# Will this change to a Trainium2 kernel pass its check?

The kernel runs 3 model parts in a row (loftr, wavlm, wan) on the 8 cores of one Trainium2 chip. It is written with Tile and Bass and kept as a source tree under src/, which a build step joins into one file. The check builds it, runs it in the instruction-level simulator with the race detector on, and compares the outputs with a reference. The source before the change passes.

## The change

~~~diff
--- a/src/schedule.py
+++ b/src/schedule.py
@@ -39,39 +39,38 @@
     with s.block(h, "stream_loftr_o", gate=l["l_got"]):
         loftr_front.later_loads(s, l, ins, ("o", "mup"))
     loftr.queries(h, k, l)
-    with h.section("small_wavlm", [s.late]):
-        wavlm_loads.small_loads(h, s.late, nc.scalar, k, w, ins)
     loftr.prefix(h, k, l)
     exchange.scatter(tc, (l["l_pab"][:, :], l["l_pre"][:, :]), pattern=exchange.ROWS)
     loftr.inside(h, k, l)
     wan.mem_columns(h, k, n)
-    with h.section("small_wan", [s.late]):
-        wan_loads.vector_rows(h, s.late, nc.scalar, k["rows2"], ins)
-    with s.block(h, "stream_wavlm", gate=l["l_pab"]):
+    with s.block(h, "stream_wavlm", gate=l["l_pab"], small=s.late):
         loftr_front.later_loads(s, l, ins, ("mdown",))
+        wavlm_loads.bias_loads(s.late, nc.sync, w, ins)
         wavlm_loads.loads(s, w, ins, ("k", "v", "q"))
+        wavlm_loads.small_loads(h, s.late, nc.sync, k, w, ins)
+        wan_loads.vector_rows(h, s.late, nc.sync, k["rows2"], ins)
         wan_loads.slot_columns(h, s, n, ins)
     loftr.closing(h, k, l, n)
     with s.block(h, "stream_wavlm_o"):
         wavlm_loads.loads(s, w, ins, ("o",))
-    wavlm.vector_table(h, k, w)
-    wan.cond(h, k, n)
     wavlm.project(h, s, k, w, l["l_y"], l["l_y"][:, :, 0:NA])
     exchange.gather(tc, (flat(w["w_kg"]), flat3(w["w_ks"])), (w["w_vg"][:, :, :], w["w_vs"][:, :]))
     loftr.rows_out(h, k, l)
-    wan.keep_warm(h, k, 14)
+    wavlm.vector_table(h, k, w)
+    wan.keep_warm(h, k, 10)
     exchange.quiet_gather(
         tc, n["n_kv2g"][:, :, :, :, :].rearrange("p t a r c -> p (t a) r c"), flat(n["n_kvs2"], "p t a c -> p (t a) c"),
         "R p j c -> S p j R c", w["w_vg"][:, :, :])
-    wavlm.attention(h, s, k, w, l["l_y"], l["l_y"][:, :, 0:NA])
+    wavlm.attention(h, k, w, l["l_y"], l["l_y"][:, :, 0:NA])
     with s.block(h, "stream_mod", gate=w["w_vg"], small=s.late):
         wavlm_loads.ffn_loads(s, w, ins)
         wan_loads.mod_columns(s, n, ins, 0)
         wan_loads.mod_columns(s, n, ins, 1)
         wan_loads.late_small(h, s.late, nc.sync, n, ins)
     exchange.gather(tc, *((flat(w[f"w_xg{c}"]), flat3(w[f"w_nb{c}"])) for c in range(2)))
+    wan.cond(h, k, n)
     wan.modulation(h, k, n)
-    wan.cross_keys(h, k, n)
+    wan.rope_tables(h, k, n)
     exchange.gather(tc, (n["n_modg"][:, :].rearrange("p (r c) -> p r c", r=8), n["n_msend"][:, :]), stream="mod")
     exchange.quiet_gather(tc, y0_all[:, :, :], l["l_ynat"][:, :], "R p f -> S R p f", w["w_xg1"][:, :, :, :])
     with s.block(h, "stream_slots", gate=w["w_xg1"]):
@@ -79,44 +78,47 @@
     wavlm.feed_forward(h, k, w)
     exchange.scatter(tc, *((flat(w[f"w_parts{c}"]), flat(w[f"w_part{c}"])) for c in range(2)))
     wan.spread(h, k, n)
-    wan.fold(h, n, range(0, 6))
+    wan.fold(h, n, range(0, 3))
     wan.keep_warm(h, k, 8)
     with s.block(h, "stream_o", gate=w["w_parts1"]):
-        wan_loads.square(s, n, ins, "o", range(0, 2))
+        wan_loads.square(s, n, ins, "cq", range(3, 4))
     wavlm.finish(h, k, w)
     wan.input_norm(h, k, n, w)
     exchange.gather(tc, (flat(n["n_ng"]), flat3(n["n_wn"])))
-    wan.rope_tables(h, k, n)
+    wan.fold(h, n, range(3, 6))
+    wan.keep_warm(h, k, 12)
     with s.block(h, "stream_cq", gate=n["n_ng"]):
-        wan_loads.square(s, n, ins, "cq", range(3, 4))
-        wan_loads.square(s, n, ins, "o", range(2, 3))
-    wan.keep_warm(h, k, 8)
+        wan_loads.square(s, n, ins, "o", range(0, 2))
     wan.queries_keys(h, k, n)
     exchange.gather(tc, (n["n_sg"][:, :], n["n_srow"][:, :]), pattern="R p f -> S (R p) f")
     wan.values_rope(h, k, n)
     wan.keep_warm(h, k, 6, bank=5)
     with s.block(h, "stream_co", gate=n["n_sg"]):
-        wan_loads.square(s, n, ins, "o", range(3, 4))
-        wan_loads.square(s, n, ins, "co", range(0, 2))
+        wan_loads.square(s, n, ins, "o", range(2, 4))
+        wan_loads.square(s, n, ins, "co", range(0, 3))
     wan.self_attention(h, k, n)
     exchange.scatter(tc, (flat(n["n_recv"]), flat(n["n_send"])))
-    wan.keep_warm(h, k, 10)
+    wan.normal_keys(h, k, n)
+    wan.turn_keys(h, k, n)
+    wan.keep_warm(h, k, 3)
     wan.zeros(h, n)
     wavlm.rows_out(h, k, w)
     with s.block(h, "stream_last", gate=n["n_recv"]):
-        wan_loads.square(s, n, ins, "co", range(2, 4))
+        wan_loads.square(s, n, ins, "co", range(3, 4))
     wan.token_stages(h, k, n, w)
     with s.block(h, "stream_ffn"):
         wan_loads.feed_forward(s, n, ins)
     exchange.gather(tc, *((flat(n[f"n_hg{c}"]), flat3(n[f"n_h3{c}"])) for c in range(4)))
     exchange.quiet_gather(tc, y1_all[:, :, :], w["w_ynat"][:, :], "R p f -> S R p f", n["n_hg3"][:, :, :, :])
+    y0 = outs[0]
+    gate = nc.sync.keepalive_nop([nc.sync.lower_ap(n["n_hg3"][:, :, :, :])])
+    with tc.issue_after(gate.ins):
+        nc.sync.dma_start(out=y0[0:512, :].rearrange("(r p) f -> r p f", p=NA), in_=y0_all[:, 0:NA, :])
+        nc.sync.dma_start(out=y0[512:640, :].rearrange("(r p) f -> r p f", p=NB), in_=y0_all[:, NA:, :])
+        nc.sync.dma_start(out=outs[1][:, :].rearrange("(r p) f -> r p f", p=NA), in_=y1_all[:, :, :])
     wan.keep_warm(h, k, 10)
     wan.feed_forward(h, k, n)
     exchange.scatter(tc, *((flat(n[f"n_parts{c}"]), flat(n[f"n_part{c}"])) for c in range(4)))
-    y0 = outs[0]
-    nc.scalar.dma_start(out=y0[0:512, :].rearrange("(r p) f -> r p f", p=NA), in_=y0_all[:, 0:NA, :])
-    nc.scalar.dma_start(out=y0[512:640, :].rearrange("(r p) f -> r p f", p=NB), in_=y0_all[:, NA:, :])
-    nc.scalar.dma_start(out=outs[1][:, :].rearrange("(r p) f -> r p f", p=NA), in_=y1_all[:, :, :])
     wan.finish(h, k, n)
     exchange.gather(tc, (n["n_yall"][:, :, :], n["n_ynat"][:, :]))
     for half in range(2):
--- a/src/wan/crosskv.py
+++ b/src/wan/crosskv.py
@@ -34,29 +34,26 @@
         lane, copy = (act, nc.scalar.copy) if tt else (dve, nc.vector.tensor_copy)
         lane.wait(h.pe, counts[tt])
         lane.holds(t["n_kvs2"], at=lane.up(copy(t["n_kvs2"][:, tt, :, :], bank[:, 0:384].rearrange("p (a c) -> p a c", a=2))))
-def keys(h, k, t, banks):
+def _rows(t, tt):
+    return t["n_kv2g"][:, tt, 0, :, :].rearrange("p r c -> p (r c)")
+def normal_keys(h, k, t):
+    nc, act, dve = h.nc, h.act, h.dve
+    vecs = k["vecs2"]
+    nc.vector.tensor_tensor(t["n_gg"][:, :], vecs[:, G_CQ : G_CQ + 12], vecs[:, G_CK : G_CK + 12], ALU.mult)
+    for tt in range(2):
+        act.then(nc.scalar.activation(t["n_junk"][:, :], _rows(t, tt), ACT.Square, accum_out=t["n_r2"][:, tt : tt + 1]))
+    dve.wait(act, norms.rsqrt(h, t["n_r2"][:, :], t["n_r2"][:, :], 1.0 / D, EPS))
+    for tt in range(2):
+        ins = nc.vector.tensor_scalar(_rows(t, tt), _rows(t, tt), t["n_r2"][:, tt : tt + 1], None, ALU.mult)
+    dve.up(ins)
+def turn_keys(h, k, t, banks):
     nc, pe, act, dve = h.nc, h.pe, h.act, h.dve
-    vecs = k["vecs2"]
-    dve.up(nc.vector.tensor_tensor(t["n_gg"][:, :], vecs[:, G_CQ : G_CQ + 12], vecs[:, G_CK : G_CK + 12], ALU.mult))
-    gains = dve.n
-    for tt in range(2):
-        src = t["n_kv2g"][:, tt, 0, :, :].rearrange("p r c -> p (r c)")
-        act.then(nc.scalar.activation(t["n_junk"][:, :], src, ACT.Square, accum_out=t["n_r2"][:, tt : tt + 1]))
-    scale = norms.rsqrt(h, t["n_r2"][:, :], t["n_r2"][:, :], 1.0 / D, EPS)
-    dve.wait(act, scale)
-    for tt in range(2):
-        src = t["n_kv2g"][:, tt, 0, :, :].rearrange("p r c -> p (r c)")
-        ins = nc.vector.tensor_scalar(src, src, t["n_r2"][:, tt : tt + 1], None, ALU.mult)
-    pe.wait(dve, dve.up(ins))
-    act.wait(dve, gains)
-    free = {}
-    for b in range(3):
-        bank = banks[b]
+    for b, bank in enumerate(banks):
         view = bank[:, :].bitcast(BF16)
         for i in range(4):
             head = b * 4 + i
             for tt in range(2):
-                src = t["n_kv2g"][:, tt, 0, :, :].rearrange("p r c -> p (r c)")[:, head * 128 : head * 128 + 128]
+                src = _rows(t, tt)[:, head * 128 : head * 128 + 128]
                 ins = nc.tensor.transpose(view[:, i * 256 + tt * 128 : i * 256 + tt * 128 + 128], src, k["ident"][:, :])
         turned = pe.up(ins)
         lane = act if b % 2 else dve
--- a/src/wan/layer.py
+++ b/src/wan/layer.py
@@ -26,12 +26,17 @@
         h.pe.holds(*_names(t, "mem", "memT"), k["ident"], *h.bank[0:3])
         h.act.holds(t["n_memT"], h.bank[1])
         h.dve.holds(t["n_memT"], h.bank[0], h.bank[2])
-def cross_keys(h, k, t):
-    with h.section("wan_keys"):
-        crosskv.keys(h, k, t, h.bank[0:3])
+def normal_keys(h, k, t):
+    with h.section("wan_normal_keys"):
+        crosskv.normal_keys(h, k, t)
+        h.act.holds(*_names(t, "kv2g", "junk", "r2"))
+        h.dve.holds(*_names(t, "kv2g", "gg", "r2"), k["vecs2"])
+def turn_keys(h, k, t):
+    with h.section("wan_turn_keys"):
+        crosskv.turn_keys(h, k, t, h.bank[0:3])
         h.pe.holds(t["n_kv2g"], k["ident"], *h.bank[0:3])
-        h.act.holds(*_names(t, "kv2g", "junk", "r2", "gg", "k2T"), *h.bank[0:3])
-        h.dve.holds(*_names(t, "kv2g", "gg", "r2", "k2T"), k["vecs2"], *h.bank[0:3])
+        h.act.holds(*_names(t, "gg", "k2T"), h.bank[1])
+        h.dve.holds(*_names(t, "gg", "k2T"), h.bank[0], h.bank[2])
 def spread(h, k, t):
     with h.section("wan_spread"):
         mod.slot_bias(h, k, t, h.bank[5], mod.spread(h, t))
--- a/src/wavlm/attend.py
+++ b/src/wavlm/attend.py
@@ -2,14 +2,15 @@
 from src.common import attend
 from src.wavlm.config import N
 BF16 = mybir.dt.bfloat16
-def window_attention(h, s, k, t):
+def window_attention(h, k, t):
     nc, pe, act, dve = h.nc, h.pe, h.act, h.dve
     first = (h.me(nc.tensor) // 4) * 4
-    window = h.me(nc.sync) // 4
+    mine = h.me(nc.gpsimd) // 4
     vg = t["w_vg"][:, :, :].rearrange("p (w a b) f -> p w a b f", w=2, a=2)
     for b in range(2):
-        s.v.up(nc.sync.dma_start(out=t["w_vn"][b * 64 : b * 64 + 64, :, :], in_=vg[:, window, :, b, :]), 16)
-    s.v.holds(t["w_vn"], t["w_vg"])
+        ins = nc.gpsimd.tensor_copy(t["w_vn"][b * 64 : b * 64 + 64, :, :], vg[:, mine, :, b, :])
+    values = h.pool.up(ins)
+    h.pool.holds(t["w_vn"], t["w_vg"], at=values)
     def score(pair, out):
         nc.tensor.matmul(out, lhsT=k["flip"][:, :], rhs=t["w_pos"][:, pair, :], start=True, stop=False, skip_group_check=True)
         return nc.tensor.matmul(
@@ -19,7 +20,7 @@
     done = attend.weights(
         h, k, score=score, banks=h.bank[0:3], p=t["w_p"], pT=t["w_pT"], neg=t["w_neg"], total=t["w_sum"], turn_banks=h.bank[3:5],
     )
-    pe.wait(s.v, s.v.n)
+    pe.wait(h.pool, values)
     for part in range(2):
         bank = h.bank[part]
         pe.wait(*done[part])
--- a/src/wavlm/layer.py
+++ b/src/wavlm/layer.py
@@ -21,10 +21,10 @@
         h.nc.gpsimd.memset(k["rows2"][:, :], 0.0)
         h.pool.up(h.nc.gpsimd.memset(t["w_qbd"][:, :, :, :], 0.0))
         h.pool.holds(t["w_qbd"], k["rows2"])
-def attention(h, s, k, t, src, view):
-    with h.section("wavlm_attend", [s.v]):
+def attention(h, k, t, src, view):
+    with h.section("wavlm_attend"):
         used = [*h.bank[0:5], *h.bank[6:8]]
-        attend.window_attention(h, s, k, t)
+        attend.window_attention(h, k, t)
         close.project(h, k, t, view)
         h.table(GELU)
         h.pe.holds(*_names(t, "kg", "qbd", "pos", "p", "vn", "pT", "mixT", "wo", "bias", "x1b", "sq"), *used)
--- a/src/wavlm/qkv.py
+++ b/src/wavlm/qkv.py
@@ -9,13 +9,15 @@
 def ffn_loads(s, t, ins):
     for name in ("up", "down"):
         s.halves(("w", name), t["w_w" + name], ins["wavlm_w_" + name], parts=1)
+def bias_loads(lane, engine, t, ins):
+    for i, b in enumerate(("b_q", "b_k", "b_v", "b_o", "b_down")):
+        if b != "b_v":
+            lane.up(engine.dma_start(out=t["w_bias"][:, i, :], in_=ins["wavlm_" + b].rearrange("(n p) -> n p", p=128)), 16)
+    lane.up(engine.dma_start(out=t["w_bv"][0:1, :], in_=ins["wavlm_b_v"].unsqueeze(0)), 16)
+    lane.holds(t["w_bias"], t["w_bv"])
 def small_loads(h, lane, engine, k, t, ins):
     def up(dst, src):
         lane.up(engine.dma_start(out=dst, in_=src), 16)
-    for i, b in enumerate(("b_q", "b_k", "b_v", "b_o", "b_down")):
-        if b != "b_v":
-            up(t["w_bias"][:, i, :], ins["wavlm_" + b].rearrange("(n p) -> n p", p=128))
-    up(t["w_bv"][0:1, :], ins["wavlm_b_v"].unsqueeze(0))
     me = h.me(engine)
     pos = ins["wavlm_pos_bias"]
     for hh in range(2):
@@ -24,7 +26,7 @@
     for name, row in (("g_a", 0), ("b_a", 6), ("g_m", 12), ("b_m", 18), ("b_up", 24)):
         vec = ins["wavlm_" + name].rearrange("(n p) -> n p", p=128)
         up(k["rows2"][row : row + vec.shape[0], :], vec)
-    lane.holds(t["w_bias"], t["w_pos"], t["w_bv"], k["rows2"])
+    lane.holds(t["w_pos"], k["rows2"])
 def project(h, s, k, t, x):
     nc, pe, act, dve = h.nc, h.pe, h.act, h.dve
     def product(bank, name, row):
~~~

## Review

The diff moves wan.rope_tables, drops cross_keys, and calls normal_keys and turn_keys. The tiles they touch include n_junk, n_r2, n_gg, n_k2T, n_kv2g and the rope tables. Where are n_junk, n_r2, n_gg, n_k2T and n_kv2g placed, and which lines in src/ mention them?

~~~text
$ grep -rnE 'n_junk|n_r2\b|"junk"|"r2"|n_gg|"gg"|k2T|kv2g|"n_hg3"|n_hg3' src
src/wan/tokens.py:71:                out, lhsT=t["n_q2p"][:, pair, 2 * hh : 2 * hh + 2, :], rhs=t["n_k2T"][:, 2 * pair + hh, :],
src/wan/tokens.py:84:                v = t["n_kv2g"][:, rt, 1, :, :].rearrange("p r c -> p (r c)")
src/wan/layer.py:32:        h.pe.holds(t["n_kv2g"], k["ident"], *h.bank[0:3])
src/wan/layer.py:33:        h.act.holds(*_names(t, "kv2g", "junk", "r2", "gg", "k2T"), *h.bank[0:3])
src/wan/layer.py:34:        h.dve.holds(*_names(t, "kv2g", "gg", "r2", "k2T"), k["vecs2"], *h.bank[0:3])
src/wan/layer.py:94:        h.pe.holds(*_names(t, "mixB", "bias", "x2b", "sq", "q2p", "k2T", "p2", "pT2", "kv2g", "cmix", "wco0", "wco1", "wco2", "wco3", "x3b"))
src/wan/crosskv.py:40:    dve.up(nc.vector.tensor_tensor(t["n_gg"][:, :], vecs[:, G_CQ : G_CQ + 12], vecs[:, G_CK : G_CK + 12], ALU.mult))
src/wan/crosskv.py:43:        src = t["n_kv2g"][:, tt, 0, :, :].rearrange("p r c -> p (r c)")
src/wan/crosskv.py:44:        act.then(nc.scalar.activation(t["n_junk"][:, :], src, ACT.Square, accum_out=t["n_r2"][:, tt : tt + 1]))
src/wan/crosskv.py:45:    scale = norms.rsqrt(h, t["n_r2"][:, :], t["n_r2"][:, :], 1.0 / D, EPS)
src/wan/crosskv.py:48:        src = t["n_kv2g"][:, tt, 0, :, :].rearrange("p r c -> p (r c)")
src/wan/crosskv.py:49:        ins = nc.vector.tensor_scalar(src, src, t["n_r2"][:, tt : tt + 1], None, ALU.mult)
src/wan/crosskv.py:59:                src = t["n_kv2g"][:, tt, 0, :, :].rearrange("p r c -> p (r c)")[:, head * 128 : head * 128 + 128]
src/wan/crosskv.py:66:            out, src, g = t["n_k2T"][:, head, :], view[:, i * 256 : i * 256 + 256], t["n_gg"][:, head : head + 1]
src/wan/plan.py:17:    ("n_junk", [128, 1536], BF16, "W1", 66048),
src/wan/plan.py:18:    ("n_junk32", [128, 2, 3, 128], F32, "W2", 30720),
src/wan/plan.py:20:    ("n_kv2g", [128, 2, 2, 8, 192], BF16, "WM", 0),
src/wan/plan.py:21:    ("n_k2T", [128, 12, 256], BF16, "WM", 12288),
src/wan/plan.py:29:    ("n_gg", [128, 12], F32, "CK", 16224),
src/wan/plan.py:30:    ("n_r2", [128, 2], F32, "CK", 16288),
src/wan/mod.py:61:            tmp = t["n_junk32"][:, slot, :, :]
src/schedule.py:64:        tc, n["n_kv2g"][:, :, :, :, :].rearrange("p t a r c -> p (t a) r c"), flat(n["n_kvs2"], "p t a c -> p (t a) c"),
src/schedule.py:112:    exchange.quiet_gather(tc, y1_all[:, :, :], w["w_ynat"][:, :], "R p f -> S R p f", n["n_hg3"][:, :, :, :])
~~~

The grep placed n_junk in W1 at 66048, n_k2T in WM at 12288, n_gg and n_r2 in CK, all in src/wan/plan.py lines 17 to 30. Which other tiles of that file lie in those regions, and at which offsets do they overlap n_junk?

~~~text
$ cat -n src/wan/plan.py | sed -n '1,80p'
1	from src.common.arena import BF16, F32
2	ROWS = [
3	    ("n_wmod", [128, 12, 1152], BF16, "W1", 36864),
4	    *((f"n_wo{q}", [128, 3, 1536], BF16, "W1", 9216 * q) for q in range(4)),
5	    *((f"n_wcq{q}", [128, 3, 1536], BF16, "W1", 36864 + 9216 * q) for q in range(4)),
6	    *((f"n_wco{q}", [128, 3, 1536], BF16, "W2", 9216 * q) for q in range(4)),
7	    ("n_wup", [128, 12, 560], BF16, "W1", 0),
8	    ("n_wdown", [112, 5, 1536], BF16, "W1", 13440),
9	    *((f"n_hg{c}", [128, 8, 3, 64], BF16, "W1", 36864 + 3072 * c) for c in range(4)),
10	    *((f"n_part{c}", [128, 8, 3, 64], BF16, "W1", 49152 + 3072 * c) for c in range(4)),
11	    *((f"n_parts{c}", [128, 8, 3, 64], BF16, "W1", 61440 + 3072 * c) for c in range(4)),
12	    ("n_raw", [128, 12, 3, 256], BF16, "W1", 0),
13	    ("n_wckv", [128, 12, 384], BF16, "WM", 18432),
14	    ("n_wf", [128, 6, 6, 128], BF16, "WF", 0),
15	    ("n_mem", [128, 2, 1536], BF16, "W2", 36864),
16	    ("n_memT", [128, 12, 256], BF16, "W2", 27648),
17	    ("n_junk", [128, 1536], BF16, "W1", 66048),
18	    ("n_junk32", [128, 2, 3, 128], F32, "W2", 30720),
19	    ("n_kvs2", [128, 2, 2, 192], BF16, "AC", 31232),
20	    ("n_kv2g", [128, 2, 2, 8, 192], BF16, "WM", 0),
21	    ("n_k2T", [128, 12, 256], BF16, "WM", 12288),
22	    ("n_modg", [128, 72], F32, "CK", 15456),
23	    ("n_mods", [128, 72], F32, "CK", 15744),
24	    ("n_sc", [128, 12], BF16, "CK", 16032),
25	    ("n_mod0", [128, 12], BF16, "CK", 16064),
26	    ("n_bslot", [128, 8], F32, "CK", 16096),
27	    ("n_btmp", [128, 6], F32, "CK", 16320),
28	    ("n_msend", [128, 9], F32, "CK", 16160),
29	    ("n_gg", [128, 12], F32, "CK", 16224),
30	    ("n_r2", [128, 2], F32, "CK", 16288),
31	    ("n_bias", [12, 4, 128], BF16, "CK", 7264),
32	    ("n_bckv", [1, 384], BF16, "CK", 5152),
33	    ("n_wn", [128, 6, 64], BF16, "AC", 29888),
34	    ("n_ng", [128, 8, 6, 64], BF16, "W2", 18432),
35	    ("n_csn", [128, 12, 64], BF16, "W1", 64512),
36	    ("n_dup", [128, 12, 128], BF16, "W2", 24576),
37	    ("n_cs", [128, 2, 768], BF16, "WM", 24576),
38	    ("n_kq", [128, 1792], BF16, "AC", 0),
39	    ("n_rot", [128, 1792], BF16, "AC", 3584),
40	    ("n_sqr", [128, 2, 512], BF16, "AC", 7168),
41	    ("n_t1", [128, 2, 512], BF16, "AC", 9216),
42	    ("n_t2", [128, 2, 512], BF16, "AC", 33472),
43	    ("n_rk", [128, 512], F32, "AC", 11264),
44	    ("n_p", [128, 3, 512], BF16, "AC", 13312),
45	    ("n_v", [128, 4, 256], BF16, "AC", 16384),
46	    ("n_pT", [128, 4, 768], BF16, "WM", 18432),
47	    ("n_srow", [1, 1024], BF16, "AC", 25280),
48	    ("n_sg", [8, 1024], BF16, "AC", 31424),
49	    ("n_neg", [128, 6], F32, "AC", 23296),
50	    ("n_tot", [128, 6], F32, "AC", 23328),
51	    ("n_rq", [128, 6], F32, "AC", 23360),
52	    ("n_send", [128, 8, 2, 64], BF16, "AC", 18432),
53	    ("n_recv", [128, 8, 2, 64], BF16, "AC", 20480),
54	    ("n_mixB", [128, 4, 64], BF16, "AC", 22784),
55	    ("n_x2", [128, 12, 64], F32, "W2", 36864),
56	    ("n_x2b", [128, 12, 64], BF16, "W2", 39936),
57	    ("n_x3", [128, 12, 64], F32, "W2", 41472),
58	    ("n_x3b", [128, 12, 64], BF16, "W2", 44544),
59	    ("n_q2p", [128, 6, 4, 64], BF16, "AC", 0),
60	    ("n_p2", [128, 6, 256], BF16, "AC", 3072),
61	    ("n_pT2", [128, 12, 128], BF16, "AC", 6144),
62	    ("n_cmix", [128, 12, 64], BF16, "AC", 9216),
63	    ("n_c", [128, 12, 64], F32, "AC", 10752),
64	    ("n_sq", [128, 12, 64], BF16, "AC", 13824),
65	    ("n_n", [128, 12, 64], BF16, "AC", 15360),
66	    *((f"n_h3{c}", [128, 3, 64], BF16, "AC", 16896 + 384 * c) for c in range(4)),
67	    ("n_rs", [128, 64], F32, "AC", 22528),
68	    ("n_hid", [112, 5, 512], BF16, "WM", 18432),
69	    ("n_y", [128, 12, 64], BF16, "AC", 0),
70	    ("n_ynat", [128, 768], BF16, "AC", 3072),
71	    ("n_yall", [128, 8, 768], BF16, "WM", 0),
72	]
~~~

The table answers: n_junk covers W1 bytes 66048 to 69120 and n_wcq3 covers 64512 to 73728, so they share bytes; n_csn also starts at 64512. The changed order loads "cq" 3 before normal_keys writes n_junk. Which lines of src/wan/tokens.py, a file that the first grep printed for n_k2T, read the query weights?

~~~text
$ cat -n src/wan/tokens.py | sed -n '22,84p'
22	    return [lambda c=c: wait(c) for c in counts]
23	def output(h, k, t, y):
24	    nc, pe, act, dve = h.nc, h.pe, h.act, h.dve
25	    recv = t["n_recv"]
26	    pairs = recv[:, :, :, :].rearrange("p (j e) a n -> p j e a n", e=2)
27	    mixB = dve.up(nc.vector.tensor_tensor(t["n_mixB"][:, :, :], pairs[:, :, 0, 1, :], pairs[:, :, 1, 1, :], ALU.add))
28	    def mix(head):
29	        j, i = divmod(head, 3)
30	        return t["n_mixB"][:, j, :] if i == 1 else recv[:, 2 * j + i // 2, 0, :]
31	    done = matmul.square(
32	        h, banks=h.bank[2:4], w=quarters(t, "o"), x=mix, bias=t["n_bias"][:, 0, :], pick=k["pick64"],
33	        ready=[lambda: pe.wait(dve, mixB), lambda: None])
34	    pe.holds(*(t[f"n_wo{q}"] for q in range(4)), t["n_recv"], at=done[1])
35	    x2 = gated(h, t, banks=h.bank[2:4], done=done, gate=GATE1, base=lambda b: y, out="n_x2")
36	    counts = []
37	    for b in range(2):
38	        act.wait(dve, x2[b])
39	        counts.append(act.up(nc.scalar.copy(t["n_x2b"][:, 6 * b : 6 * b + 6, :], t["n_x2"][:, 6 * b : 6 * b + 6, :])))
40	    return counts
41	def queries(h, k, t, x2b):
42	    nc, pe, act, dve = h.nc, h.pe, h.act, h.dve
43	    banks = h.bank[5:7]
44	    done = matmul.square(
45	        h, banks=banks, w=quarters(t, "cq"), x=t["n_x2b"], bias=t["n_bias"][:, 1, :], pick=k["pick64"],
46	        ready=halves(lambda c: pe.wait(act, c), x2b))
47	    pe.holds(*(t[f"n_wcq{q}"] for q in range(4)), at=done[1])
48	    total = h.bank[7][:, 0:N]
49	    for b, bank in enumerate(banks):
50	        act.wait(pe, done[b])
51	        sq = act.up(nc.scalar.activation(t["n_sq"][:, 6 * b : 6 * b + 6, :], tiles(bank), ACT.Square))
52	        pe.wait(act, sq)
53	        for i in range(6):
54	            kk = 6 * b + i
55	            ins = nc.tensor.matmul(total, lhsT=k["ones"][:, :], rhs=t["n_sq"][:, kk, :], start=kk == 0, stop=kk == KT - 1)
56	    act.wait(pe, pe.up(ins))
57	    scale = norms.rsqrt(h, t["n_rs"][:, :], total, 1.0 / D, EPS, factor=math.log(SCALE))
58	    dve.wait(act, scale)
59	    rs = t["n_rs"][:, :].unsqueeze(1).unsqueeze(1).to_broadcast([128, 3, 2, N])
60	    for b, bank in enumerate(banks):
61	        out = t["n_q2p"][:, 3 * b : 3 * b + 3, 0:4:3, :]
62	        ins = nc.vector.tensor_tensor(out, bank[:, 0:384].rearrange("p (a e n) -> p a e n", e=2, n=N), rs, ALU.mult)
63	    return dve.up(ins)
64	def cross(h, k, t, q):
65	    have = []
66	    nc, pe, act, dve = h.nc, h.pe, h.act, h.dve
67	    pe.wait(dve, q)
68	    def score(pair, out):
69	        for hh in range(2):
70	            ins = nc.tensor.matmul(
71	                out, lhsT=t["n_q2p"][:, pair, 2 * hh : 2 * hh + 2, :], rhs=t["n_k2T"][:, 2 * pair + hh, :],
72	                start=hh == 0, stop=hh == 1, skip_group_check=True,
73	            )
74	        return ins
75	    done = attend.weights(
76	        h, k, score=score, banks=h.bank[0:3], p=t["n_p2"], pT=t["n_pT2"], neg=t["n_neg"], total=t["n_tot"], turn_banks=h.bank[3:5]
77	    )
78	    for part in range(2):
79	        bank = h.bank[part]
80	        pe.wait(*done[part])
81	        for i in range(6):
82	            head = part * 6 + i
83	            for rt in range(2):
84	                v = t["n_kv2g"][:, rt, 1, :, :].rearrange("p r c -> p (r c)")
~~~

The table also places n_csn, n_dup, n_cs and n_raw beside weights, and the diff moves rope_tables, fold and the "o" loads. Which lines of src/ read or write n_csn, n_dup and n_raw, and where is the arena class defined?

~~~text
$ grep -rnE 'csn|n_dup|"dup"|n_raw|"raw"|wcq|def slot_columns|class Arena|"W1"|arena\.|def square|def rope_tables|def fold|def keep_warm' src
src/wan/tokens.py:47:    pe.holds(*(t[f"n_wcq{q}"] for q in range(4)), at=done[1])
src/wan/layer.py:19:def keep_warm(h, k, count, bank=7):
src/wan/layer.py:38:        h.pe.holds(*_names(t, "raw", "mod0"), h.bank[5])
src/wan/layer.py:40:def fold(h, t, rows):
src/wan/layer.py:43:        h.act.holds(*_names(t, "raw", "mods", "junk32"))
src/wan/layer.py:44:        h.dve.holds(*_names(t, "raw", "mods", "wf", "junk32"))
src/wan/layer.py:45:def rope_tables(h, k, t):
src/wan/layer.py:48:        h.pe.holds(t["n_dup"], k["ident"], *h.bank[4:6])
src/wan/layer.py:50:        h.dve.holds(*_names(t, "csn", "dup", "cs"), h.bank[4])
src/wan/rope.py:6:    out = t["n_dup"][:, :, :].rearrange("p a (i u) -> p a i u", u=2)
src/wan/rope.py:7:    dup = dve.up(nc.vector.tensor_copy(out, t["n_csn"][:, :, :].unsqueeze(3).to_broadcast([128, 12, 64, 2])))
src/wan/rope.py:12:            ins = nc.tensor.transpose(view[:, i * 128 : i * 128 + 128], t["n_dup"][:, b * 6 + i, :], k["ident"][:, :])
src/wan/plan.py:3:    ("n_wmod", [128, 12, 1152], BF16, "W1", 36864),
src/wan/plan.py:4:    *((f"n_wo{q}", [128, 3, 1536], BF16, "W1", 9216 * q) for q in range(4)),
src/wan/plan.py:5:    *((f"n_wcq{q}", [128, 3, 1536], BF16, "W1", 36864 + 9216 * q) for q in range(4)),
src/wan/plan.py:7:    ("n_wup", [128, 12, 560], BF16, "W1", 0),
src/wan/plan.py:8:    ("n_wdown", [112, 5, 1536], BF16, "W1", 13440),
src/wan/plan.py:9:    *((f"n_hg{c}", [128, 8, 3, 64], BF16, "W1", 36864 + 3072 * c) for c in range(4)),
src/wan/plan.py:10:    *((f"n_part{c}", [128, 8, 3, 64], BF16, "W1", 49152 + 3072 * c) for c in range(4)),
src/wan/plan.py:11:    *((f"n_parts{c}", [128, 8, 3, 64], BF16, "W1", 61440 + 3072 * c) for c in range(4)),
src/wan/plan.py:12:    ("n_raw", [128, 12, 3, 256], BF16, "W1", 0),
src/wan/plan.py:17:    ("n_junk", [128, 1536], BF16, "W1", 66048),
src/wan/plan.py:35:    ("n_csn", [128, 12, 64], BF16, "W1", 64512),
src/wan/plan.py:36:    ("n_dup", [128, 12, 128], BF16, "W2", 24576),
src/wan/mod.py:36:                bank[:, i : i + 1], lhsT=t["n_raw"][:, kk, i // 2, (i % 2) * 128 : (i % 2) * 128 + 128],
src/wan/mod.py:51:def fold(h, t, rows):
src/wan/mod.py:59:            low = t["n_raw"][:, 6 + kk, :, bass.ds(at[0], 128)]
src/wan/mod.py:60:            top = t["n_raw"][:, kk, :, bass.ds(at[1], 128)]
src/wan/loads.py:33:def slot_columns(h, s, t, ins):
src/wan/loads.py:37:        s.load(t["n_raw"][:, :, i, :], weight_view(ins["wan_" + name])[:, :, bass.ds(first * 128, 256)], t["n_raw"])
src/wan/loads.py:38:def square(s, t, ins, name, parts):
src/wan/loads.py:55:        lane.up(engine.dma_start(out=t["n_csn"][:, i * 6 : i * 6 + 4, :], in_=src), 16)
src/wan/loads.py:56:        lane.up(engine.dma_start(out=t["n_csn"][:, i * 6 + 4 : i * 6 + 6, :], in_=src[:, bass.ds(half * 2, 2), :]), 16)
src/wan/loads.py:57:    lane.holds(t["n_bias"], t["n_csn"])
src/schedule.py:25:    k = arena.plan(consts.ROWS)
src/schedule.py:26:    l, w, n = arena.plan(loftr_plan.ROWS), arena.plan(wavlm_plan.ROWS), arena.plan(wan_plan.ROWS)
src/common/arena.py:11:class Arena:
src/common/ffn.py:42:def fold(h, k, *, parts, bias, banks):
src/common/matmul.py:38:def square(h, *, banks, w, x, bias, pick, ready, n=64):
src/loftr/plan.py:3:    ("l_wk", [128, 6, 768], BF16, "W1", 0),
(45 lines in all)
~~~

src/wan/tokens.py lines 44 to 47 read n_wcq0 to n_wcq3 in queries, so n_junk threatens n_wcq3 if normal_keys writes it between the "cq" 3 load and queries. n_csn is loaded at src/wan/loads.py lines 55 and 56; n_raw is read at src/wan/mod.py lines 36, 59 and 60. The grep points to the class in src/common/arena.py: does it give n_junk its own tile, or order overlapping tiles?

~~~text
$ cat -n src/common/arena.py | sed -n '1,60p'
1	from concourse import mybir
2	BF16, F32 = mybir.dt.bfloat16, mybir.dt.float32
3	SIZES = dict(W1=73728, W2=46080, WM=27648, WF=9216, CK=16384, AC=38912)
4	def region_starts():
5	    at, out = 0, {}
6	    for name, size in SIZES.items():
7	        out[name] = at
8	        at += size
9	    return out, at
10	STARTS, TOTAL = region_starts()
11	class Arena:
12	    def __init__(self, nc):
13	        self.nc = nc
14	        self.base = -(-nc.sbuf_base // 32) * 32
15	        self.fence = nc.alloc_sbuf_tensor("arena", [128, TOTAL], mybir.dt.uint8, align_bytes=32)
16	        self.placed = {}
17	    def place(self, name, shape, dtype, region, offset=0):
18	        size = mybir.dt.size(dtype)
19	        for n in shape[1:]:
20	            size *= n
21	        assert offset % 32 == 0 and offset + size <= SIZES[region], (name, offset, size, region)
22	        t = self.nc.alloc_sbuf_tensor_at(name, list(shape), dtype, offset=self.base + STARTS[region] + offset)
23	        self.placed[name] = t
24	        return t
25	    def plan(self, rows):
26	        return {name: self.place(name, shape, dtype, region, offset) for name, shape, dtype, region, offset in rows}
~~~

The grep printed the section functions in src/wan/layer.py, with n_raw, n_csn and n_dup holds at lines 38 to 50. Where in this file is queries called?

~~~text
$ cat -n src/wan/layer.py | sed -n '17,96p'
17	        h.pe.holds(*_names(t, "wmod", "sc"), h.bank[7])
18	        h.dve.holds(t["n_msend"], k["vecs2"], h.bank[7])
19	def keep_warm(h, k, count, bank=7):
20	    with h.section("warm"):
21	        warm(h, k, h.bank[bank], count)
22	        h.pe.holds(k["ident"], h.bank[bank])
23	def mem_columns(h, k, t):
24	    with h.section("wan_mem"):
25	        crosskv.turn_mem(h, k, t, h.bank[0:3])
26	        h.pe.holds(*_names(t, "mem", "memT"), k["ident"], *h.bank[0:3])
27	        h.act.holds(t["n_memT"], h.bank[1])
28	        h.dve.holds(t["n_memT"], h.bank[0], h.bank[2])
29	def cross_keys(h, k, t):
30	    with h.section("wan_keys"):
31	        crosskv.keys(h, k, t, h.bank[0:3])
32	        h.pe.holds(t["n_kv2g"], k["ident"], *h.bank[0:3])
33	        h.act.holds(*_names(t, "kv2g", "junk", "r2", "gg", "k2T"), *h.bank[0:3])
34	        h.dve.holds(*_names(t, "kv2g", "gg", "r2", "k2T"), k["vecs2"], *h.bank[0:3])
35	def spread(h, k, t):
36	    with h.section("wan_spread"):
37	        mod.slot_bias(h, k, t, h.bank[5], mod.spread(h, t))
38	        h.pe.holds(*_names(t, "raw", "mod0"), h.bank[5])
39	        h.dve.holds(*_names(t, "mod0", "modg", "mods", "bslot", "btmp"), k["vecs2"], k["percore"], h.bank[5])
40	def fold(h, t, rows):
41	    with h.section("wan_fold"):
42	        mod.fold(h, t, rows)
43	        h.act.holds(*_names(t, "raw", "mods", "junk32"))
44	        h.dve.holds(*_names(t, "raw", "mods", "wf", "junk32"))
45	def rope_tables(h, k, t):
46	    with h.section("wan_tables"):
47	        rope.tables(h, k, t, h.bank[4:6])
48	        h.pe.holds(t["n_dup"], k["ident"], *h.bank[4:6])
49	        h.act.holds(t["n_cs"], h.bank[5])
50	        h.dve.holds(*_names(t, "csn", "dup", "cs"), h.bank[4])
51	def input_norm(h, k, t, w):
52	    with h.section("wan_input"):
53	        close.input_norm(h, k, t, w, lambda i: None)
54	        h.pe.holds(w["w_y"], w["w_sq"], k["ones"], *h.bank[6:8])
55	        h.act.holds(w["w_c"], w["w_sq"], w["w_rs"], h.bank[7])
56	        h.dve.holds(w["w_y"], w["w_c"], w["w_rs"], t["n_wn"], *h.bank[6:8])
57	def queries_keys(h, k, t):
58	    with h.section("wan_qk"):
59	        qkv.project(h, k, t)
60	        h.pe.holds(*_names(t, "ng", "wf", "sqr"), k["cols"], *h.bank[0:6])
61	        h.act.holds(*_names(t, "sqr", "bslot"), *h.bank[0:6])
62	        h.dve.holds(*_names(t, "kq", "bslot"), k["vecs2"], *h.bank[0:6])
63	def values_rope(h, k, t):
64	    with h.section("wan_rope"):
65	        done = []
66	        for i, slot in enumerate((KA, KB, QA, QB)):
67	            done.append(rope.rotate(
68	                h, k, t, at=qkv.AT[slot], n=qkv.WIDTH[slot], bank=h.bank[i], buffer=i % 2, free=done[i - 2] if i > 1 else 0,
69	                table=512 if slot == QB else 0))
70	        qkv.values(h, t)
71	        h.pe.holds(*_names(t, "ng", "wf", "kq"), k["swap"], *h.bank[0:4], *h.bank[6:8])
72	        h.act.holds(t["n_v"], *h.bank[6:8])
73	        h.pool.holds(*_names(t, "kq", "cs", "t1"))
74	        h.dve.holds(*_names(t, "v", "cs", "t1", "t2", "rot"), *h.bank[0:4], *h.bank[6:8])
75	def self_attention(h, k, t):
76	    with h.section("wan_selfatt"):
77	        keys, rq = selfatt.scales(h, k, t)
78	        selfatt.attention(h, k, t, keys, rq)
79	        h.pe.holds(*_names(t, "sg", "rot", "p", "v", "pT"), k["ones"], k["ident"], *h.bank)
80	        h.act.holds(*_names(t, "rk", "rq", "p", "neg", "tot", "pT", "send", "bslot"), *h.bank)
81	        h.dve.holds(*_names(t, "rk", "rq", "rot", "p", "neg", "tot", "pT", "send", "bslot"), k["percore"], *h.bank)
82	def zeros(h, t):
83	    with h.section("wan_zeros"):
84	        h.pool.up(h.nc.gpsimd.memset(t["n_q2p"][:, :, 1:3, :], 0.0))
85	        h.pool.holds(t["n_q2p"])
86	def token_stages(h, k, t, w):
87	    with h.section("wan_tokens"):
88	        x2b = tokens.output(h, k, t, w["w_y"][:, :, :])
89	        q = tokens.queries(h, k, t, x2b)
90	        cmix = tokens.cross(h, k, t, q)
91	        x3b = tokens.cross_output(h, k, t, cmix)
92	        tokens.second_norm(h, k, t, x3b)
93	        h.table(GELU)
94	        h.pe.holds(*_names(t, "mixB", "bias", "x2b", "sq", "q2p", "k2T", "p2", "pT2", "kv2g", "cmix", "wco0", "wco1", "wco2", "wco3", "x3b"))
95	        h.pe.holds(k["pick64"], k["ones"], k["ident"], *h.bank)
96	        h.act.holds(*_names(t, "x2", "x2b", "sq", "rs", "p2", "neg", "tot", "pT2", "cmix", "x3", "x3b", "c", "n", "mods"), *h.bank)
~~~

The grep showed the tiles are made at src/schedule.py lines 25 and 26 through arena.plan. The hunks of the diff place normal_keys and the n_wcq3 load in this file. Which weight loads are issued before token_stages?

~~~text
$ cat -n src/schedule.py | sed -n '58,128p'
58	    wan.cond(h, k, n)
59	    wavlm.project(h, s, k, w, l["l_y"], l["l_y"][:, :, 0:NA])
60	    exchange.gather(tc, (flat(w["w_kg"]), flat3(w["w_ks"])), (w["w_vg"][:, :, :], w["w_vs"][:, :]))
61	    loftr.rows_out(h, k, l)
62	    wan.keep_warm(h, k, 14)
63	    exchange.quiet_gather(
64	        tc, n["n_kv2g"][:, :, :, :, :].rearrange("p t a r c -> p (t a) r c"), flat(n["n_kvs2"], "p t a c -> p (t a) c"),
65	        "R p j c -> S p j R c", w["w_vg"][:, :, :])
66	    wavlm.attention(h, s, k, w, l["l_y"], l["l_y"][:, :, 0:NA])
67	    with s.block(h, "stream_mod", gate=w["w_vg"], small=s.late):
68	        wavlm_loads.ffn_loads(s, w, ins)
69	        wan_loads.mod_columns(s, n, ins, 0)
70	        wan_loads.mod_columns(s, n, ins, 1)
71	        wan_loads.late_small(h, s.late, nc.sync, n, ins)
72	    exchange.gather(tc, *((flat(w[f"w_xg{c}"]), flat3(w[f"w_nb{c}"])) for c in range(2)))
73	    wan.modulation(h, k, n)
74	    wan.cross_keys(h, k, n)
75	    exchange.gather(tc, (n["n_modg"][:, :].rearrange("p (r c) -> p r c", r=8), n["n_msend"][:, :]), stream="mod")
76	    exchange.quiet_gather(tc, y0_all[:, :, :], l["l_ynat"][:, :], "R p f -> S R p f", w["w_xg1"][:, :, :, :])
77	    with s.block(h, "stream_slots", gate=w["w_xg1"]):
78	        wan_loads.square(s, n, ins, "cq", range(0, 3))
79	    wavlm.feed_forward(h, k, w)
80	    exchange.scatter(tc, *((flat(w[f"w_parts{c}"]), flat(w[f"w_part{c}"])) for c in range(2)))
81	    wan.spread(h, k, n)
82	    wan.fold(h, n, range(0, 6))
83	    wan.keep_warm(h, k, 8)
84	    with s.block(h, "stream_o", gate=w["w_parts1"]):
85	        wan_loads.square(s, n, ins, "o", range(0, 2))
86	    wavlm.finish(h, k, w)
87	    wan.input_norm(h, k, n, w)
88	    exchange.gather(tc, (flat(n["n_ng"]), flat3(n["n_wn"])))
89	    wan.rope_tables(h, k, n)
90	    with s.block(h, "stream_cq", gate=n["n_ng"]):
91	        wan_loads.square(s, n, ins, "cq", range(3, 4))
92	        wan_loads.square(s, n, ins, "o", range(2, 3))
93	    wan.keep_warm(h, k, 8)
94	    wan.queries_keys(h, k, n)
95	    exchange.gather(tc, (n["n_sg"][:, :], n["n_srow"][:, :]), pattern="R p f -> S (R p) f")
96	    wan.values_rope(h, k, n)
97	    wan.keep_warm(h, k, 6, bank=5)
98	    with s.block(h, "stream_co", gate=n["n_sg"]):
99	        wan_loads.square(s, n, ins, "o", range(3, 4))
100	        wan_loads.square(s, n, ins, "co", range(0, 2))
101	    wan.self_attention(h, k, n)
102	    exchange.scatter(tc, (flat(n["n_recv"]), flat(n["n_send"])))
103	    wan.keep_warm(h, k, 10)
104	    wan.zeros(h, n)
105	    wavlm.rows_out(h, k, w)
106	    with s.block(h, "stream_last", gate=n["n_recv"]):
107	        wan_loads.square(s, n, ins, "co", range(2, 4))
108	    wan.token_stages(h, k, n, w)
109	    with s.block(h, "stream_ffn"):
110	        wan_loads.feed_forward(s, n, ins)
111	    exchange.gather(tc, *((flat(n[f"n_hg{c}"]), flat3(n[f"n_h3{c}"])) for c in range(4)))
112	    exchange.quiet_gather(tc, y1_all[:, :, :], w["w_ynat"][:, :], "R p f -> S R p f", n["n_hg3"][:, :, :, :])
113	    wan.keep_warm(h, k, 10)
114	    wan.feed_forward(h, k, n)
115	    exchange.scatter(tc, *((flat(n[f"n_parts{c}"]), flat(n[f"n_part{c}"])) for c in range(4)))
116	    y0 = outs[0]
117	    nc.scalar.dma_start(out=y0[0:512, :].rearrange("(r p) f -> r p f", p=NA), in_=y0_all[:, 0:NA, :])
118	    nc.scalar.dma_start(out=y0[512:640, :].rearrange("(r p) f -> r p f", p=NB), in_=y0_all[:, NA:, :])
119	    nc.scalar.dma_start(out=outs[1][:, :].rearrange("(r p) f -> r p f", p=NA), in_=y1_all[:, :, :])
120	    wan.finish(h, k, n)
121	    exchange.gather(tc, (n["n_yall"][:, :, :], n["n_ynat"][:, :]))
122	    for half in range(2):
123	        dst = outs[2][:, half * 768 : half * 768 + 768].rearrange("(r p) f -> p r f", p=NA)
124	        (nc.sync, nc.scalar)[half].dma_start(out=dst, in_=n["n_yall"][half * 64 : half * 64 + 64, :, :])
~~~

src/wan/layer.py line 89 calls queries inside token_stages, which the diff keeps after normal_keys. src/common/arena.py line 22 places n_junk as a separate tensor at its fixed offset, so those bytes really overlap n_wcq3. What in lib/concourse checks whether a read meets bytes written through another tensor?

~~~text
$ grep -rnE '[Uu]ninit|stale|overwritten|another tensor|owner|last_writer|alloc_sbuf_tensor_at|keepalive_nop' lib/concourse
(library or docs, not printed)
~~~

The n_wcq3 load stands in an s.block, and normal_keys and queries run in an h.section with lane holds; the diff also uses s.block with small for moved small loads and tc.issue_after for the output stores. In which lines of src/ are s.block, h.section and the lane holds defined?

~~~text
$ grep -rnE 'def (section|holds|block|load|up|wait|then|halves|issue_after|quarters)\b|issue_after|keepalive_nop|alloc_sbuf_tensor_at|s\.late|self\.late|self\.v\b' src
src/wan/tokens.py:9:def quarters(t, name):
src/wan/tokens.py:21:def halves(wait, counts):
src/wan/loads.py:8:    def up(dst, src):
src/wavlm/qkv.py:13:    def up(dst, src):
src/schedule.py:24:    s.small, s.rows, s.late, s.v = (Lane(tc, None, n) for n in ("small", "rows", "late", "v"))
src/schedule.py:33:    with s.block(h, "stream_loftr", small=s.late):
src/schedule.py:36:        wan_loads.bias_rows(s.late, nc.sync, n, ins)
src/schedule.py:42:    with h.section("small_wavlm", [s.late]):
src/schedule.py:43:        wavlm_loads.small_loads(h, s.late, nc.scalar, k, w, ins)
src/schedule.py:48:    with h.section("small_wan", [s.late]):
src/schedule.py:49:        wan_loads.vector_rows(h, s.late, nc.scalar, k["rows2"], ins)
src/schedule.py:67:    with s.block(h, "stream_mod", gate=w["w_vg"], small=s.late):
src/schedule.py:71:        wan_loads.late_small(h, s.late, nc.sync, n, ins)
src/common/arena.py:22:        t = self.nc.alloc_sbuf_tensor_at(name, list(shape), dtype, offset=self.base + STARTS[region] + offset)
src/common/stream.py:11:    def block(self, h, name, gate=None, small=None):
src/common/stream.py:15:                h.sp.up(sp.keepalive_nop([sp.lower_ap(gate[:])]))
src/common/stream.py:18:    def load(self, dst, src, holds, engine=None):
src/common/stream.py:27:    def halves(self, key, dst, w, parts=2):
src/common/lanes.py:6:    def up(self, ins, by=1):
src/common/lanes.py:10:    def then(self, ins):
src/common/lanes.py:13:    def wait(self, lane, count):
src/common/lanes.py:16:    def holds(self, *tensors, at=None):
src/common/lanes.py:37:    def section(self, name, extra=()):
src/common/ffn.py:4:def up(h, *, x, w, bias, hid, tiles, rows, banks):
src/common/exchange.py:14:    gate = pool.keepalive_nop([pool.lower_ap(after)])
src/common/exchange.py:15:    with tc.issue_after(gate.ins):
src/loftr/front.py:64:    def wait(tile, kk):
src/build.py:158:def load(name):
~~~

The library grep named a switch for uninitialized reads in timeline_sim.py line 176; how an overlapping tensor is treated stayed open. The src grep points holds to src/common/lanes.py line 16 and section to line 37. What does a hold register for n_junk and n_wcq3?

~~~text
$ cat -n src/common/lanes.py | sed -n '1,75p'
1	from contextlib import contextmanager
2	LN_EXP, GELU = "natural_log_exp_and_others", "gelu_apprx_tanh_and_others"
3	class Lane:
4	    def __init__(self, tc, engine, name):
5	        self.e, self.sem, self.n, self.held = engine, tc.alloc_semaphore(name), 0, []
6	    def up(self, ins, by=1):
7	        ins.then_inc(self.sem, by)
8	        self.n += by
9	        return self.n
10	    def then(self, ins):
11	        self.wait(self, self.up(ins))
12	        return self.n
13	    def wait(self, lane, count):
14	        if count:
15	            self.e.wait_ge(lane.sem, count)
16	    def holds(self, *tensors, at=None):
17	        self.held.append((at, [t[:] for t in tensors]))
18	class Hands:
19	    def __init__(self, tc):
20	        self.tc, self.nc = tc, tc.nc
21	        nc = tc.nc
22	        self.pe, self.act, self.dve, self.pool = (
23	            Lane(tc, e, n) for e, n in ((nc.tensor, "pe"), (nc.scalar, "act"), (nc.vector, "dve"), (nc.gpsimd, "pool"))
24	        )
25	        self.sp = Lane(tc, nc.sync, "sp")
26	        self.lanes = [self.pe, self.act, self.dve, self.pool, self.sp]
27	        self._me = {}
28	        self.bank = [nc.alloc_psum_tensor(f"bank{i}", [128, 512]) for i in range(8)]
29	    def me(self, engine):
30	        key = str(engine.engine)
31	        if key not in self._me:
32	            self._me[key] = engine.partition_id()
33	        return self._me[key]
34	    def table(self, name):
35	        self.nc.scalar.preload_act_table_set(name)
36	    @contextmanager
37	    def section(self, name, extra=()):
38	        done = {}
39	        lanes = [*self.lanes, *extra]
40	        for lane in lanes:
41	            lane.n, lane.held = 0, []
42	        with self.tc.tile_critical(name=name, done=done):
43	            yield
44	            for lane in lanes:
45	                assert lane.n or not lane.held, f"{name}: {lane.sem} holds tensors but never counts"
46	                if lane.n:
47	                    done[(lane.sem, lane.n)] = []
48	                for at, tensors in lane.held:
49	                    done.setdefault((lane.sem, at or lane.n), []).extend(tensors)
~~~

The outcome of reading n_wcq3 after n_junk was written turns on the simulator's read check, whose switch check_uninitialized_reads the earlier library grep named. Which lines in bass_interp.py and the stubs track what tensor wrote each byte?

~~~text
$ grep -rnE 'check_uninitialized_reads|now another|belongs to|other tensor|different tensor|overlapping tensor|class .*Uninit|StaleRead|clobber' lib/concourse
(library or docs, not printed)
~~~

The stub bass_interp_rust.pyi near line 462 showed a read check that is on by default and, when on, raises if the bytes read are unwritten or were last written through another tensor. In lanes.py, holds (lines 16 and 17) and section (lines 37 to 49) list held tensors under semaphore counts in done, and nothing there restores overwritten bytes. The src grep points to src/common/stream.py lines 11 to 27: how do the gated block and its loads hold n_wcq3?

~~~text
$ cat -n src/common/stream.py | sed -n '1,45p'
1	from contextlib import contextmanager
2	from src.common.lanes import Lane
3	RING = 12
4	class Stream:
5	    def __init__(self, tc):
6	        self.tc = tc
7	        self.ring = [Lane(tc, tc.nc.sync, f"ring{i}") for i in range(RING)]
8	        self.turn = 0
9	        self.at = {}
10	    @contextmanager
11	    def block(self, h, name, gate=None, small=None):
12	        with h.section(name, [*self.ring, *([small] if small else [])]):
13	            if gate is not None:
14	                sp = self.tc.nc.sync
15	                h.sp.up(sp.keepalive_nop([sp.lower_ap(gate[:])]))
16	                h.sp.holds(gate)
17	            yield
18	    def load(self, dst, src, holds, engine=None):
19	        lane = self.ring[self.turn % RING]
20	        self.turn += 1
21	        engine = engine or self.tc.nc.sync
22	        if lane.n:
23	            engine.wait_ge(lane.sem, lane.n)
24	        lane.up(engine.dma_start(out=dst, in_=src), 16)
25	        lane.holds(holds, at=lane.n)
26	        return lane, lane.n
27	    def halves(self, key, dst, w, parts=2):
28	        src = weight_view(w)
29	        kt = src.shape[1]
30	        for i in range(parts):
31	            rows = slice(i * kt // parts, (i + 1) * kt // parts)
32	            self.at[(*key, i)] = self.load(dst[:, rows, :], src[:, rows, :], dst)
33	def weight_view(w):
34	    return w.rearrange("(k p) n -> p k n", p=128)
~~~

The block and loads in src/common/stream.py lines 12 to 25 hold n_wcq3 per ring count and gate the issue; nothing there protects its bytes after the load. The moved small loads, Pool copy and output stores stay open. Does the run stop on the read of n_wcq3 after n_junk was written?

## Verdict

1. The change loads "cq" 3 in stream_o and moves the key normalisation from before the query weights' loads (src/schedule.py line 74, then lines 78 and 91) to after self_attention.
2. src/wan/plan.py line 5 puts n_wcq3 at W1 36864 + 9216 * 3 = 64512; its size is 3 * 1536 * 2 = 9216, so it ends at 73728. Line 17 puts n_junk at 66048 with 1536 * 2 = 3072 bytes, ending at 69120. n_junk lies inside n_wcq3.
3. Before, the Act squares wrote n_junk (src/wan/crosskv.py line 44) ahead of the n_wcq3 load, which then replaced the scratch bytes.
4. Now normal_keys writes n_junk after that load. token_stages calls queries (src/wan/layer.py line 89), which reads n_wcq0 to n_wcq3 (src/wan/tokens.py lines 44 to 47). No load of n_wcq3 follows in between in the changed order.
5. The holds and section in src/common/lanes.py lines 16 to 49 list tensors under semaphore counts and restore no bytes. Tile likely orders load, write and read, so likely no race. With its read check on, as by default, the simulator raises on bytes last written through another tensor (bass_interp_rust.pyi line 462).
6. n_csn (64512 to 66048) is also under n_wcq3, but rope_tables moved ahead of the load. fold 3 to 5 stays ahead of the "o" 0 and 1 loads over n_raw.
7. Open: the small loads on sync, the Pool copy of w_vn, the early output stores; weighed as less likely.

Forecast: bad read.

## The check

~~~text
tile_stack_loftr_wavlm_wan.py: 37 modules, 1911 lines
E   concourse.bass_interp.WorkerFailure: Worker process crashed during simulation: 1 (exit code 1), 2 (exit code 1), 3 (exit code 1), 4 (exit code 1), 5 (exit code 1), 6 (exit code 1), 7 (exit code 1), 8 (exit code 1)
E   Worker 1 raised RuntimeError: Attempt to read data for sbuf tensor timed_kernel/n_wcq3_192 (id: 105) accessed memory that's potentially conflicting with
E     - timed_kernel/n_junk_216 (debug: Some(OpDebugInfo(OpDebugInfoData { op_name: None, tensorizer_id: None, filename: Some("tile_stack_loftr_wavlm_wan.py"), lineno: Some(25), bass_funcname: Some("common_arena__Arena.place"), kernel_name: Some("test_tile_stack_loftr_wavlm_wan:timed_kernel"), 
E    [len(self.mem_ids) = 186]
E   caused by RuntimeError: in instruction I-2597: OpDebugInfo(OpDebugInfoData { op_name: None, tensorizer_id: None, filename: Some("tile_stack_loftr_wavlm_wan.py"), lineno: Some(222), bass_funcname: Some("common_matmul__weight_cols"), kernel_name: Some("test_tile_stack_loftr_wavlm_wan:timed_kernel"), 
E   (The other workers' errors are in this exception's `raised`, and on stderr.)
1 failed
~~~

## Finding the cause

The run answered yes: I-2597 read n_wcq3 and met bytes of n_junk, from common_matmul weight_cols. n_junk needs 3072 bytes that nothing live holds between normal_keys and token_stages. Which tiles of every plan lie in WM, W2 and WF, so that a free place can be chosen?

~~~text
$ grep -rnE '"(WM|W2|WF)", ' src
src/wan/plan.py:6:    *((f"n_wco{q}", [128, 3, 1536], BF16, "W2", 9216 * q) for q in range(4)),
src/wan/plan.py:13:    ("n_wckv", [128, 12, 384], BF16, "WM", 18432),
src/wan/plan.py:14:    ("n_wf", [128, 6, 6, 128], BF16, "WF", 0),
src/wan/plan.py:15:    ("n_mem", [128, 2, 1536], BF16, "W2", 36864),
src/wan/plan.py:16:    ("n_memT", [128, 12, 256], BF16, "W2", 27648),
src/wan/plan.py:18:    ("n_junk32", [128, 2, 3, 128], F32, "W2", 30720),
src/wan/plan.py:20:    ("n_kv2g", [128, 2, 2, 8, 192], BF16, "WM", 0),
src/wan/plan.py:21:    ("n_k2T", [128, 12, 256], BF16, "WM", 12288),
src/wan/plan.py:34:    ("n_ng", [128, 8, 6, 64], BF16, "W2", 18432),
src/wan/plan.py:36:    ("n_dup", [128, 12, 128], BF16, "W2", 24576),
src/wan/plan.py:37:    ("n_cs", [128, 2, 768], BF16, "WM", 24576),
src/wan/plan.py:46:    ("n_pT", [128, 4, 768], BF16, "WM", 18432),
src/wan/plan.py:55:    ("n_x2", [128, 12, 64], F32, "W2", 36864),
src/wan/plan.py:56:    ("n_x2b", [128, 12, 64], BF16, "W2", 39936),
src/wan/plan.py:57:    ("n_x3", [128, 12, 64], F32, "W2", 41472),
src/wan/plan.py:58:    ("n_x3b", [128, 12, 64], BF16, "W2", 44544),
src/wan/plan.py:68:    ("n_hid", [112, 5, 512], BF16, "WM", 18432),
src/wan/plan.py:71:    ("n_yall", [128, 8, 768], BF16, "WM", 0),
src/wavlm/plan.py:3:    ("w_wk", [128, 6, 768], BF16, "W2", 0),
src/wavlm/plan.py:4:    ("w_wv", [128, 6, 768], BF16, "W2", 9216),
src/wavlm/plan.py:5:    ("w_wq", [128, 6, 768], BF16, "W2", 18432),
src/wavlm/plan.py:6:    ("w_wo", [128, 6, 768], BF16, "W2", 27648),
src/wavlm/plan.py:7:    ("w_wup", [128, 6, 384], BF16, "W2", 36864),
src/wavlm/plan.py:8:    ("w_wdown", [128, 3, 768], BF16, "W2", 41472),
src/wavlm/plan.py:13:    ("w_pos", [128, 6, 256], BF16, "WF", 0),
src/wavlm/plan.py:14:    ("w_qbd", [128, 6, 2, 64], BF16, "WF", 3072),
src/wavlm/plan.py:15:    ("w_vn", [128, 2, 768], BF16, "WF", 4608),
src/wavlm/plan.py:31:    *((f"w_xg{c}", [128, 8, 3, 64], BF16, "W2", 3072 * c) for c in range(2)),
src/wavlm/plan.py:32:    *((f"w_part{c}", [128, 8, 3, 64], BF16, "W2", 6144 + 3072 * c) for c in range(2)),
src/wavlm/plan.py:33:    *((f"w_parts{c}", [128, 8, 3, 64], BF16, "W2", 12288 + 3072 * c) for c in range(2)),
src/common/consts.py:22:    ("rows2", [128, 128], BF16, "WF", 7680),
src/loftr/plan.py:22:    ("l_qa", [128, 12, 128], BF16, "WM", 0),
src/loftr/plan.py:23:    ("l_qb", [128, 12, 128], BF16, "WM", 3072),
src/loftr/plan.py:30:    ("l_sm", [80, 12, 128], BF16, "WM", 6144),
~~~

The table in src/wan/plan.py line 37 gives n_cs 3072 bytes at WM 24576, the size of n_junk. Which lines of src/ read or write n_cs, and does any of them come after values_rope?

~~~text
$ grep -rnE 'n_cs"|"cs"|n_cs\b|n_hid|"hid"|n_pT"|n_wckv|"wckv"' src
src/wan/layer.py:54:        h.act.holds(t["n_cs"], h.bank[5])
src/wan/layer.py:55:        h.dve.holds(*_names(t, "csn", "dup", "cs"), h.bank[4])
src/wan/layer.py:78:        h.pool.holds(*_names(t, "kq", "cs", "t1"))
src/wan/layer.py:79:        h.dve.holds(*_names(t, "v", "cs", "t1", "t2", "rot"), *h.bank[0:4], *h.bank[6:8])
src/wan/layer.py:107:        have = ffn.up(h, x=x, w=t["n_wup"], bias=bias, hid=t["n_hid"], tiles=UP_TILES, rows=UP_ROWS, banks=h.bank)
src/wan/layer.py:109:        ffn.down(h, hid=t["n_hid"], w=t["n_wdown"], part=part, tiles=UP_TILES, rows=UP_ROWS, banks=h.bank, have=have, reuse=UP_TILES)
src/wan/layer.py:110:        h.pe.holds(*x, *_names(t, "wup", "wdown", "hid"), *h.bank)
src/wan/layer.py:111:        h.act.holds(t["n_hid"], k["vecs2"], *h.bank)
src/wan/crosskv.py:28:            ins = nc.tensor.matmul(out, lhsT=t["n_memT"][:, kk, tt * 128 : tt * 128 + 128], rhs=t["n_wckv"][:, kk, :], start=False, stop=kk == 11)
src/wan/rope.py:16:        lane.up(copy(t["n_cs"][:, b, :], view))
src/wan/rope.py:21:    cos, sin = (t["n_cs"][:, i, table : table + n] for i in (0, 1))
src/wan/plan.py:13:    ("n_wckv", [128, 12, 384], BF16, "WM", 18432),
src/wan/plan.py:37:    ("n_cs", [128, 2, 768], BF16, "WM", 24576),
src/wan/plan.py:46:    ("n_pT", [128, 4, 768], BF16, "WM", 18432),
src/wan/plan.py:68:    ("n_hid", [112, 5, 512], BF16, "WM", 18432),
src/wan/loads.py:28:        s.load(t["n_wckv"][:, :, i * 192 : i * 192 + 192], weight_view(ins["wan_" + name]), t["n_wckv"])
src/wan/selfatt.py:58:        moved[u] = act.up(nc.scalar.copy(t["n_pT"][:, :, u * 128 : u * 128 + 128], view.rearrange("p (r t) -> p r t", r=4)))
src/wan/selfatt.py:82:        ins = nc.tensor.matmul(h.bank[0][:, :], lhsT=t["n_v"][:, rt, 0:128], rhs=t["n_pT"][:, rt, 0:512], start=rt == 0, stop=rt == 3)
src/wan/selfatt.py:94:        ins = nc.tensor.matmul(h.bank[1][:, 0:256], lhsT=t["n_v"][:, rt, 128:256], rhs=t["n_pT"][:, rt, 512:768], start=rt == 0, stop=rt == 3)
src/wavlm/layer.py:41:        h.pe.holds(*x, *_names(t, "wup", "wdown", "hid"), *h.bank)
src/loftr/layer.py:68:        h.pe.holds(n["n_memT"], n["n_wckv"], n["n_bckv"], at=counts[1])
src/loftr/layer.py:70:        h.pe.holds(*_names(t, "sm", "v1", "qa", "qb", "pab", "mix", "mixT", "x1b", "sq", "h", "hid", "wo", "wup", "wdown", "bias"), *h.bank)
src/loftr/layer.py:73:        h.act.holds(*_names(t, "mixT", "x1", "x1b", "c", "sq", "hid", "n", "h"), k["vecs"], *h.bank)
~~~

The stopped run printed the n_wcq3 conflict; other workers' errors are in the log. Does check.log name any conflicting or uninitialized tile other than n_junk and n_wcq3, or any race?

~~~text
$ grep -rnE 'potentially conflicting|timed_kernel/n_|timed_kernel/w_|uninitialized|RaceCondition|SemaphoreRace|deadlock' check.log
33:RuntimeError: Attempt to read data for sbuf tensor timed_kernel/n_wcq3_192 (id: 105) accessed memory that's potentially conflicting with
53:RuntimeError: Attempt to read data for sbuf tensor timed_kernel/n_wcq3_192 (id: 105) accessed memory that's potentially conflicting with
73:RuntimeError: Attempt to read data for sbuf tensor timed_kernel/n_wcq3_192 (id: 105) accessed memory that's potentially conflicting with
93:RuntimeError: Attempt to read data for sbuf tensor timed_kernel/n_wcq3_192 (id: 105) accessed memory that's potentially conflicting with
113:RuntimeError: Attempt to read data for sbuf tensor timed_kernel/n_wcq3_192 (id: 105) accessed memory that's potentially conflicting with
133:RuntimeError: Attempt to read data for sbuf tensor timed_kernel/n_wcq3_192 (id: 105) accessed memory that's potentially conflicting with
153:RuntimeError: Attempt to read data for sbuf tensor timed_kernel/n_wcq3_192 (id: 105) accessed memory that's potentially conflicting with
173:RuntimeError: Attempt to read data for sbuf tensor timed_kernel/n_wcq3_192 (id: 105) accessed memory that's potentially conflicting with
190:E   Worker 1 raised RuntimeError: Attempt to read data for sbuf tensor timed_kernel/n_wcq3_192 (id: 105) accessed memory that's potentially conflicting with
191:E     - timed_kernel/n_junk_216 (debug: Some(OpDebugInfo(OpDebugInfoData { op_name: None, tensorizer_id: None, filename: Some("tile_stack_loftr_wavlm_wan.py"), lineno: Some(25), bass_funcname: Some("common_arena__Arena.place"), kernel_name: Some("test_tile_stack_loftr_wavlm_wan:ti
~~~

The conflict lines that the grep of check.log printed all name n_wcq3 as the tensor read, and line 191 names n_junk as the other tensor. The grep over src shows n_cs touched in src/wan/rope.py lines 16 and 21 and held in src/wan/layer.py lines 54, 55, 78 and 79; the schedule puts values_rope before normal_keys. Does placing n_junk on the spent n_cs bytes let the kernel run through?

The message names n_wcq3 read by weight_cols while its bytes were last written through n_junk. src/wan/plan.py line 17 puts n_junk at W1 66048 to 69120, inside n_wcq3 (64512 to 73728, line 5). The change runs normal_keys after self_attention and after the stream_o load of "cq" 3. Its Act squares write n_junk over the loaded weights, and queries in src/wan/tokens.py lines 44 to 47 then reads n_wcq3. Before, cross_keys wrote n_junk ahead of that load. WM 24576 to 27648 fits the 3072 bytes. n_cs lies there and values_rope, which comes earlier, is done with it. n_pT ends at 18432 + 6144 = 24576, n_hid at 18432 + 5120 = 23552, and n_k2T at 12288 + 6144 = 18432.

~~~diff
--- a/src/wan/plan.py
+++ b/src/wan/plan.py
@@ -14,7 +14,7 @@
     ("n_wf", [128, 6, 6, 128], BF16, "WF", 0),
     ("n_mem", [128, 2, 1536], BF16, "W2", 36864),
     ("n_memT", [128, 12, 256], BF16, "W2", 27648),
-    ("n_junk", [128, 1536], BF16, "W1", 66048),
+    ("n_junk", [128, 1536], BF16, "WM", 24576),
     ("n_junk32", [128, 2, 3, 128], F32, "W2", 30720),
     ("n_kvs2", [128, 2, 2, 192], BF16, "AC", 31232),
     ("n_kv2g", [128, 2, 2, 8, 192], BF16, "WM", 0),
~~~

The read of n_wcq3 will likely find its own bytes, and the check will likely pass. The holds on n_cs order the squares of normal_keys after values_rope. A remaining fault in the moved loads or the output stores would still show.

~~~text
tile_stack_loftr_wavlm_wan.py: 37 modules, 1911 lines
Relative error of output 0 in the simulator: 3.018e-03
Relative error of output 1 in the simulator: 8.436e-03
Relative error of output 2 in the simulator: 8.074e-03
1 passed
~~~

## Why

In src/wan/plan.py, n_wcq3 fills W1 bytes 64512 to 73728, and n_junk was placed at 66048 to 69120, inside it. The change put the squares that write n_junk into normal_keys, after stream_o loads n_wcq3 and before token_stages, where queries in src/wan/tokens.py reads n_wcq3. The run of the changed kernel stopped in weight_cols: the read of n_wcq3 was refused as potentially conflicting with n_junk. The run with n_junk moved to WM 24576, where n_cs lies, passed; that placement was the single edit, so the two runs isolate the overlap.

Writing n_junk over bytes of n_wcq3 between its load and its read failed, while writing it there before the load, as the source before the change did, or after values_rope on the bytes of n_cs, as the passing version does, held.

Read before the verdict: src/wan/plan.py:1-80, src/wan/tokens.py:22-84, src/common/arena.py:1-60, src/wan/layer.py:17-96, src/schedule.py:58-128, src/common/lanes.py:1-75, src/common/stream.py:1-45.
